# Will this change to a Trainium2 kernel pass its check?

The kernel runs 3 model parts in a row (falcon, hunyuan, whisper) on the 8 cores of one Trainium2 chip. It is written with Tile and Bass and kept as a source tree under src/, which a build step joins into one file. The check builds it, runs it in the instruction-level simulator with the race detector on, and compares the outputs with a reference. The source before the change passes.

## The change

~~~diff
--- a/src/common/ffn.py
+++ b/src/common/ffn.py
@@ -25,10 +25,26 @@
             nc.tensor.matmul(ps[rows, 128 * j:128 * j + 128], recv[:, r, j, :], env.consts.ident[:],
                              start=False, stop=j == count - 1 and r == 7)
     return ps[rows, :]
+def total_few(env, recv, bias, n, span, banks):
+    nc, count = env.nc, recv.shape[2]
+    ps = env.bank("few_ps", [128, count, n], F32, banks[0])
+    for r in range(8):
+        nc.tensor.matmul(ps[:], env.consts.ident[:], recv[:, r, :, :], start=r == 0, stop=r == 7)
+    sums = env.tile("few_sums", [128, count, n], F32, span)
+    nc.vector.tensor_copy(sums[:], ps[:])
+    blocks = []
+    for i, j0 in enumerate(range(0, count, 4)):
+        k = min(4, count - j0)
+        out = env.bank("few_out", [n, 128 * k], F32, banks[i])
+        add_row(env, out[:], bias[:, 128 * j0:128 * (j0 + k)], n)
+        for j in range(k):
+            nc.tensor.matmul(out[:, 128 * j:128 * j + 128], sums[:, j0 + j, :], env.consts.ident32[:], start=False, stop=j == k - 1)
+        blocks.append(out[:])
+    return blocks
 class Sums:
     def __init__(self, env, weight, mh, bias, send_at, recv_at):
         self.env, self.weight, self.mh, self.bias = env, weight, mh, bias
-        self.send_at, self.recv_at, self.n = send_at, recv_at, 0
+        self.send_at, self.recv_at, self.n, self.few = send_at, recv_at, 0, None
     def run(self, pieces, m0, count, rows, close, banks, sum_banks, stream=None, early=False):
         env, t, n = self.env, rows.stop - rows.start, 0
         send = env.tile("send", [128, 8, count, t], BF, self.send_at[self.n % len(self.send_at)])
@@ -49,6 +65,11 @@
         if not early:
             env.exchange.all_to_all(to, send[:].rearrange(flat), stream=stream)
         yield SENT
+        if t < 32 and count > 8:
+            for i, ps in enumerate(total_few(env, recv, self.bias, t, self.few, sum_banks)):
+                close(ps, slice(128 * (m0 + 4 * i), 128 * (m0 + min(count, 4 * i + 4))))
+            yield 3.0
+            return
         for j in range(0, count, 4):
             k = min(4, count - j)
             c = slice(128 * (m0 + j), 128 * (m0 + j + k))
--- a/src/falcon/norm1.py
+++ b/src/falcon/norm1.py
@@ -1,5 +1,5 @@
-from src.common.norms import normalize, row_stats
-from src.common.types import BF
+from src.common.norms import inv_sqrt
+from src.common.types import ACTF, ALU, BF, F32
 from src.falcon.config import D, EPS, KD
 class Norm1:
     def __init__(self, env, span):
@@ -11,11 +11,22 @@
         x = self.env.tile("f_xt", [128, D], BF, self.xt[i % len(self.xt)])
         self.env.nc.sync.dma_start(out=x[:], in_=self.env.ins["falcon_x"][128 * i:128 * i + 128, :])
         return x
-    def run(self, i, x, h, at, banks):
+    def factors(self, xs, turn):
+        env, nc, n, span = self.env, self.env.nc, len(xs), self.st[turn % 2].again()
+        stats = env.tile("f_n1_st", [128, n, 4, 6], F32, span)
+        mv = env.tile("f_n1_mv", [128, n, 2], F32, span)
+        inv, shift = (env.tile(name, [128, n], F32, span) for name in ("f_n1_inv", "f_n1_shift"))
+        for j, x in enumerate(xs):
+            for c in range(4):
+                nc.vector.bn_stats(stats[:, j, c, :], x[:, 512 * c:512 * c + 512])
+            nc.vector.bn_aggr(mv[:, j, :], stats[:, j, :, :])
+        inv_sqrt(env, inv[:], mv[:, :, 1], EPS, span, "f_n1")
+        nc.vector.scalar_tensor_tensor(shift[:], mv[:, :, 0], -1.0, inv[:], ALU.mult, ALU.mult)
+        return inv, shift
+    def run(self, i, x, inv, shift, h, at, banks):
         env, nc = self.env, self.env.nc
-        mean, inv = row_stats(env, x[:], EPS, self.st[i % 2].again(), "f_n1")
         xn = env.tile("f_xn", [128, D], BF, self.xn[i % 2])
-        normalize(env, xn[:], x[:], mean, inv)
+        nc.scalar.activation(xn[:], x[:], ACTF.Identity, bias=shift, scale=inv)
         for half in range(2):
             ps = env.bank("f_n1_ps", [128, 8, 128], BF, banks[half])
             for j in range(8):
--- a/src/falcon/stages.py
+++ b/src/falcon/stages.py
@@ -36,8 +36,10 @@
         def turn(g):
             i0, n = GROUPS[g]
             hs.append(env.tile("f_h", [128, KD, 128 * n], BF, h_at[g % 2]))
+            inv, shift = n1.factors(xs[i0:i0 + n], g)
             for i in range(i0, i0 + n):
-                n1.run(i, xs[i], hs[g], 128 * (i - i0), (0, 1))
+                j = slice(i - i0, i - i0 + 1)
+                n1.run(i, xs[i], inv[:, j], shift[:, j], hs[g], 128 * (i - i0), (0, 1))
                 if i + 5 < TILES:
                     xs.append(n1.fetch(i + 5))
                 elif i + 5 == TILES:
--- a/src/hunyuan/cross.py
+++ b/src/hunyuan/cross.py
@@ -50,17 +50,17 @@
         turn_all(env, self.p_t[:, h, :, :].rearrange("p h j t -> p (h j) t"), self.p[:, h, :].rearrange("p h r -> p (h r)"), OWN, 128, 8, [turn_bank])
         run(weigh(env, lambda h: [((j, h), self.p_t[:, h, j, :]) for j in range(2)],
                   lambda jh: self.v_all[:, jh[1] // 2, jh[0], jh[1] % 2, 0:E + 1], h, E, self.mix[:, h, :], self.inv[:, h], out_bank))
-def output(env, mix_t, weight, bias, names, take, banks):
+def output(env, mix_t, weight, bias, names, take, banks, last=None):
     dense = Dense(env, weight, bias, BLOCKS3, banks)
     early = KD - 3
     for k in range(early):
         for n in range(3):
             dense.add(n, k, mix_t[:, k, :], False)
-        env.stream.done(names[k])
+        env.stream.done(names[k], last=last)
     for n in range(3):
         for k in range(early, KD):
             dense.add(n, k, mix_t[:, k, :], k == KD - 1)
         take(n, dense.ps[n][:])
-    env.stream.done(*names[early:])
+    env.stream.done(*names[early:], last=last)
     assert HEADS * E == D
 
--- a/src/hunyuan/ffn.py
+++ b/src/hunyuan/ffn.py
@@ -35,6 +35,7 @@
         recv_at = [recvs.take(size) for _ in range(recvs.left // size)]
         sums = ffn.Sums(env, lambda m, c: env.stream.take(f"h_wdn{m // 2 * 2}")[:, m % 2, c], MH, bias, send_at, recv_at)
         temp = env.tile(self.name + "_yt", [n, 512], F32, span)
+        sums.few = span if len(chunks) == 1 else None
         def close(ps, c):
             t = temp[:, 0:c.stop - c.start]
             env.nc.vector.tensor_tensor(t, ps, self.gate[0:n, c], ALU.mult)
--- a/src/hunyuan/stages.py
+++ b/src/hunyuan/stages.py
@@ -108,9 +108,6 @@
         env.fill(0.5)
         close(1)
         env.filler.finish()
-        whisper.make_room()
-        whisper.fetch()
-        env.filler.add(whisper.before((6, 7)))
         flat, mix_t = mix[:].rearrange("p r h e -> p (r h e)"), env.tile("h_mixt", [128, KD, OWN], BF, self.map.exps[1].start)
         temp = env.tile("h_gated", [OWN, D], F32, self.map.exps[0].start)
         env.filler.warm(4.5)
@@ -123,7 +120,11 @@
             nc.vector.tensor_tensor(self.xb[:, c], temp[:, c], self.x[:, c], ALU.add)
             nc.gpsimd.tensor_tensor(self.x1[:, c], temp[:, c], self.x[:, c], ALU.add)
         names = [f"h_wo{k}" for k in range(KD)]
-        cross.output(env, mix_t, lambda k: env.stream.take(names[k])[:, 0, :], self.rows[1], names, take, (0, 1, 2))
+        cross.output(env, mix_t, lambda k: env.stream.take(names[k])[:, 0, :], self.rows[1], names, take, (0, 1, 2), f"h_wcq{KD - 1}")
+        whisper.make_room()
+        whisper.fetch()
+        env.stream.pump()
+        env.filler.add(whisper.before((6, 7)))
     def cross_attention(self):
         env, nc = self.env, self.env.nc
         span = self.map.cross.again()
--- a/src/schedule.py
+++ b/src/schedule.py
@@ -51,7 +51,8 @@
     x = env.tile("w_x", [WT, WD], BF, x_at)
     hunyuan.feed_next(x[:])
     env.fill(4.0)
-    whisper.run(x, x_at, falcon.store)
-    env.filler.finish()
-    hunyuan.store()
+    def close():
+        env.filler.finish()
+        hunyuan.store()
+    whisper.run(x, x_at, falcon.store, close)
 
--- a/src/whisper/stages.py
+++ b/src/whisper/stages.py
@@ -34,7 +34,7 @@
         env.nc.vector.tensor_copy(b_ck[:, 0:2], two["b"])
         env.nc.vector.tensor_copy(b_ck[:, 2:3], one["b"])
         yield from cross_kv.run(env, self.mems, self.b_cv, b_ck[:], self.k_t, self.v, self.mem_at, self.map.frames_t, banks)
-    def run(self, x, y_at, quiet):
+    def run(self, x, y_at, quiet, close):
         env, ins, nc, cols = self.env, self.env.ins, self.env.nc, self.cols
         keep, span, temp = self.map.small3.again(), self.map.rows3.again(), self.map.temp3
         x1 = env.tile("w_x1", [T, D], F32, keep)
@@ -77,6 +77,7 @@
         env.fill(6.0)
         wide.project(env, "co", every, b_co, x1, x1, t, 0)
         norm_turn(env, h, x1[:], EPS, cols["g_m"], cols["b_m"], temp.again(), "w_n", (4, 5), 11.0)
+        close()
         t = temp.again()
         y = env.tile("w_y", [T, D], BF, y_at)
         ffn.run(env, h, b_up, b_down, x1, y, t, (0, 1, 2, 3))
~~~

## Review

The diff moves whisper.make_room, whisper.fetch and the filler past cross.output in src/hunyuan/stages.py and adds a last argument to env.stream.done. What surrounds that hunk, and which tiles does the output part place in the map's regions?

~~~text
$ cat -n src/hunyuan/stages.py | sed -n '70,149p'
70	        self.mix = env.tile("h_mix", [OWN, 8, MINE, E], BF, span)
71	        nc.gpsimd.memset(q[64:128, :, :], 0.0)
72	        nc.gpsimd.memset(k[64:128, :, :], 0.0)
73	        nc.gpsimd.memset(k[M_ROW:M_ROW + 2, :, :], 1.0)
74	        nc.gpsimd.memset(v[:, :, :, E:V_W], 1.0)
75	        project = qkv.Project(env, self.h, self.rows[0], (self.gain["qn"], self.gain["kn"]), q, k, v, self.map.exps)
76	        ps = project.multiply(0, (0, 1, 2, 3), 4)
77	        for pair in range(qkv.PAIRS):
78	            n = project.norm(pair, ps)
79	            if pair + 1 < qkv.PAIRS:
80	                ps = project.multiply(pair + 1, (0, 1, 2, 3), 4)
81	            else:
82	                env.stream.done("h_wqkv")
83	                env.fill(3.0)
84	            if pair == 0:
85	                between()
86	            else:
87	                env.fill(2.0)
88	            project.turn(pair, n, (5, 6))
89	        self.att = SelfAttention(env, q, k, v, self.map.pads.again(), self.map.exps)
90	    def attention(self, whisper):
91	        env, nc, att, mix, span = self.env, self.env.nc, self.att, self.mix, self.map.late_x.again()
92	        self.x1, self.xb_at = env.tile("h_x1", [OWN, D], F32, span), span.take(D * 2)
93	        self.xb = env.tile("h_xb", [OWN, D], BF, self.xb_at)
94	        b_cq, b_co = (row(env, f"h_b{n}", env.ins[f"hunyuan_b_{n}"], span) for n in ("cq", "co"))
95	        self.late_rows = b_cq, b_co, row(env, "h_bdown", env.ins["hunyuan_b_down"], self.map.b_down.again())
96	        def close(head):
97	            with env.exchange.open(mix[:, :, head, :]) as ex:
98	                run(att.pending)
99	                ex.all_to_all(att.rows[:, :, head, :])
100	        run(att.row_max(0, (0, 2)))
101	        env.fill(1.5)
102	        att.max_rows(0, 6)
103	        env.fill(1.0)
104	        merge(att.head(0, (2,), (4, 5)), att.row_max(1, (0,)), 1)
105	        att.max_rows(1, 6)
106	        close(0)
107	        run(att.head(1, (0, 2), (4, 5)))
108	        env.fill(0.5)
109	        close(1)
110	        env.filler.finish()
111	        whisper.make_room()
112	        whisper.fetch()
113	        env.filler.add(whisper.before((6, 7)))
114	        flat, mix_t = mix[:].rearrange("p r h e -> p (r h e)"), env.tile("h_mixt", [128, KD, OWN], BF, self.map.exps[1].start)
115	        temp = env.tile("h_gated", [OWN, D], F32, self.map.exps[0].start)
116	        env.filler.warm(4.5)
117	        for i, (k0, count) in enumerate(((0, 4), (4, 4), (8, 3))):
118	            turn_all(env, mix_t[:, k0:k0 + count, :], flat[:, 128 * k0:], OWN, 128, count, (4 + i % 2,))
119	        def take(n, ps):
120	            at, width = BLOCKS3[n]
121	            c = slice(at, at + width)
122	            nc.vector.tensor_tensor(temp[:, c], ps, self.gates[0][:, c], ALU.mult)
123	            nc.vector.tensor_tensor(self.xb[:, c], temp[:, c], self.x[:, c], ALU.add)
124	            nc.gpsimd.tensor_tensor(self.x1[:, c], temp[:, c], self.x[:, c], ALU.add)
125	        names = [f"h_wo{k}" for k in range(KD)]
126	        cross.output(env, mix_t, lambda k: env.stream.take(names[k])[:, 0, :], self.rows[1], names, take, (0, 1, 2))
127	    def cross_attention(self):
128	        env, nc = self.env, self.env.nc
129	        span = self.map.cross.again()
130	        env.stream.side(self.w_up0, self.map.qkv.start)
131	        b_cq, b_co, self.b_down = self.late_rows
132	        x_t, mix_t = (env.tile(n, [128, KD, OWN], BF, span) for n in ("h_xt", "h_mixt"))
133	        q_t = env.tile("h_cq", [128, HEADS, OWN], BF, span)
134	        nc.gpsimd.memset(q_t[64:128, :, :], 0.0)
135	        mix = env.tile("h_cmix", [OWN, HEADS, E], BF, span)
136	        self.stats = env.tile("h_n3_st", [OWN, 3, 6], F32, span)
137	        temp = span.sub(15 * 1024)
138	        for i, (k0, count) in enumerate(((0, 4), (4, 4), (8, 3))):
139	            env.filler.warm(1.0)
140	            turn_all(env, x_t[:, k0:k0 + count, :], self.xb[:, 128 * k0:], OWN, 128, count, (4 + i % 2,))
141	        cross.queries(env, x_t, b_cq, self.gain["cqn"], q_t, temp.again(), (0, 1, 2, 3), (4, 5))
142	        att = cross.Attend(env, q_t, self.k_all, self.v_all, mix, temp.again())
143	        flat, done = mix[:].rearrange("p h e -> p (h e)"), 0
144	        att.scores(0, 0)
145	        for g in range(HEADS // 4):
146	            if g + 1 < HEADS // 4:
147	                att.scores(g + 1, 2 * ((g + 1) % 2))
148	            env.fill(1.5)
149	            att.sums(g, 4, 5)
~~~

Lines 108-126 showed make_room, fetch and the filler ahead of h_mixt, h_gated and cross.output in the old order; who else lies in the map was not shown. The diff passes last= to stream.done and adds env.stream.pump(). What do done, pump and last do in the stream class?

~~~text
$ cat -n src/common/stream.py | sed -n '1,80p'
1	from src.common.arena import bytes_of
2	from src.common.types import BF
3	class Load:
4	    def __init__(self, name, shape, parts):
5	        self.name, self.shape, self.parts = name, list(shape), parts
6	        self.bytes = -(-bytes_of(self.shape, BF) // 32) * 32
7	def rows(name, w, first, count, p=128):
8	    cols = w.shape[1]
9	    src = w[first:first + count * p, :].rearrange("(k p) c -> p k c", p=p)
10	    return Load(name, [p, count, cols], [(lambda t: t[:], src)])
11	def side_by_side(name, ws, chunks, first=0):
12	    widths = [w.shape[1] for w in ws]
13	    parts, at = [], 0
14	    for w, n in zip(ws, widths):
15	        parts.append((lambda t, at=at, n=n: t[:, :, at:at + n], w[128 * first:128 * (first + chunks), :].rearrange("(k p) c -> p k c", p=128)))
16	        at += n
17	    return Load(name, [128, chunks, at], parts)
18	def columns(name, w, first, width, chunks):
19	    return Load(name, [128, chunks, width], [(lambda t: t[:], w[:, first:first + width].rearrange("(k p) c -> p k c", p=128))])
20	RING = 10
21	class Stream:
22	    def __init__(self, env, span):
23	        self.env, self.start, self.end = env, span.start, span.end
24	        self.sems, self.issued = [env.tc.alloc_semaphore(f"load{i}") for i in range(RING)], 0
25	        self.queue, self.live, self.tiles = [], [], {}
26	    def plan(self, loads):
27	        self.queue += loads
28	    def _room(self, size):
29	        used = sorted((at, at + n) for _, at, n in self.live)
30	        edges = [self.start] + [end for _, end in used], [at for at, _ in used] + [self.end]
31	        return next((at for at, stop in zip(*edges) if stop - at >= size), None)
32	    def pump(self, last=None):
33	        while self.queue and last not in self.tiles:
34	            load = self.queue[0]
35	            at = self._room(load.bytes)
36	            if at is None:
37	                return
38	            self.queue.pop(0)
39	            self._start(load, at)
40	            self.live.append((load.name, at, load.bytes))
41	    def _start(self, load, at):
42	        env, sem = self.env, self.sems[self.issued % RING]
43	        self.issued += 1
44	        tile = self.tiles[load.name] = env.tile(load.name, load.shape, BF, at)
45	        with env.tc.tile_critical(name=load.name, done={(sem, 16 * len(load.parts)): [tile]}):
46	            for dst, src in load.parts:
47	                env.nc.sync.dma_start(out=dst(tile), in_=src).then_inc(sem, 16)
48	    def load(self, tile, src):
49	        self.env.nc.sync.dma_start(out=tile, in_=src)
50	    def small(self, tile, src):
51	        self.env.nc.gpsimd.dma_start(out=tile, in_=src)
52	    def first(self, tile, src):
53	        self.env.nc.scalar.dma_start(out=tile, in_=src)
54	    def side(self, load, at):
55	        self._start(load, at)
56	    def hold(self, *aps):
57	        sp = self.env.nc.sync
58	        sp.keepalive_nop([sp.lower_ap(ap) for ap in aps])
59	    def take(self, name):
60	        assert name in self.tiles, f"{name} has no room yet; ring holds {sorted((at - self.start, n, name) for name, at, n in self.live)}"
61	        return self.tiles[name]
62	    def done(self, *names, last=None):
63	        self.live = [e for e in self.live if e[0] not in names]
64	        self.pump(last)
~~~

Lines 32-64 showed that pump starts queued loads until last is in tiles, the queue is empty or the next load finds no room, and done frees live ranges and pumps with that limit; each start takes the next of ten semaphores. Where are h_wcq, make_room, last=, side, done and pump used, and in what order is the queue planned?

~~~text
$ grep -rnE 'h_wcq|h_wo|make_room|last=|\.side\(|\.pump\(|stream\.done|\.plan\(|def fetch|\.before\(|h_wdn|Stream\(|h_wup' src
src/hunyuan/stages.py:21:    def fetch(self, temp):
src/hunyuan/stages.py:24:        env.stream.side(w_ckv, temp)
src/hunyuan/stages.py:30:        env.stream.side(w_mod, self.keep.start)
src/hunyuan/stages.py:82:                env.stream.done("h_wqkv")
src/hunyuan/stages.py:111:        whisper.make_room()
src/hunyuan/stages.py:113:        env.filler.add(whisper.before((6, 7)))
src/hunyuan/stages.py:125:        names = [f"h_wo{k}" for k in range(KD)]
src/hunyuan/stages.py:130:        env.stream.side(self.w_up0, self.map.qkv.start)
src/hunyuan/stages.py:204:        yield from self.more.up(self.b_up, 2, span, (6, 7), last=True)
src/hunyuan/stages.py:206:        env.stream.done(*[f"h_wdn{m}" for m in range(0, MH, 2)])
src/hunyuan/cross.py:18:    names = [f"h_wcq{k}" for k in range(KD)]
src/hunyuan/cross.py:26:                env.stream.done(names[k])
src/hunyuan/cross.py:59:        env.stream.done(names[k])
src/hunyuan/cross.py:64:    env.stream.done(*names[early:])
src/hunyuan/modulate.py:39:def fetch(env, every, span, temp):
src/hunyuan/plan.py:14:    return [columns(f"h_wup{m}", ins["hunyuan_w_up"], 128 * m, 384, KD) for m in range(0, MH, 3)]
src/hunyuan/plan.py:19:    out += [rows(f"h_wdn{m}", ins["hunyuan_w_down"], 128 * m, 2) for m in range(0, MH, 2)]
src/hunyuan/ffn.py:16:    def up(self, bias, groups, span, banks, last=False):
src/hunyuan/ffn.py:24:            w = env.stream.take(f"h_wup{m // 3 * 3}")
src/hunyuan/ffn.py:30:                env.stream.done(f"h_wup{m - 2}")
src/hunyuan/ffn.py:36:        sums = ffn.Sums(env, lambda m, c: env.stream.take(f"h_wdn{m // 2 * 2}")[:, m % 2, c], MH, bias, send_at, recv_at)
src/whisper/stages.py:10:    def make_room(self):
src/whisper/stages.py:15:    def fetch_vectors(self):
src/whisper/stages.py:22:    def fetch(self):
src/whisper/stages.py:24:            self.env.stream.side(load, span.start)
src/whisper/stages.py:53:        env.stream.done(*names)
src/whisper/stages.py:69:        env.stream.done("w_wcq")
src/whisper/cross_kv.py:12:def fetch(env, mems, j, mem_at):
src/whisper/wide.py:27:        env.stream.done(f"w_w{name}")
src/whisper/ffn.py:18:    env.stream.done("w_wup")
src/whisper/ffn.py:30:    env.stream.done("w_wdn")
src/schedule.py:25:        env.stream, env.pipeline = Stream(env, sbuf_map.ring), Pipeline(env)
src/schedule.py:27:        env.stream.plan(falcon_plan.qkv_loads(ins) + falcon_plan.out_loads(ins) + ffn[:3] + ffn[4:-1])
src/schedule.py:28:        env.stream.plan(hunyuan_plan.loads(ins) + whisper_plan.loads(ins))
src/schedule.py:34:    env.filler.add(hunyuan.before(sbuf_map.hall.again(), (6, 7)))
src/common/stream.py:32:    def pump(self, last=None):
src/common/stream.py:62:    def done(self, *names, last=None):
src/common/stream.py:64:        self.pump(last)
src/common/ffn.py:62:def lagged(gens, lag, before_last=None):
src/falcon/stages.py:30:        env.stream.pump("f_wk1")
(52 lines in all)
~~~

The stream lines did not show where its ring and the named regions lie. Lines 114-115 of src/hunyuan/stages.py place h_mixt and h_gated at map.exps, and the diff puts few_sums in a span. What does the map state on placement?

~~~text
$ cat -n src/sbuf_map.py | sed -n '1,80p'
1	from src.common.arena import Span
2	from src.falcon.ffn import RECVS, SENDS, SLOT
3	TOTAL = 212736
4	CONST, RING, HAND, KEEP = 2560, 57 * 1024, 5632, 27 * 1024
5	SMALL, ATT = 10 * 1024, 25088
6	HALL = 16896
7	X1 = 8192
8	class SbufMap:
9	    def __init__(self):
10	        span = Span(0, TOTAL, "sbuf")
11	        self.const, self.ring = span.sub(CONST, "constants"), span.sub(RING, "ring")
12	        self.hand = span.sub(HAND, "hand-over")
13	        self.keep = span.sub(KEEP, "kept")
14	        self.work = work = span.sub(span.left, "work")
15	        w, rest = work.start, work.start + SMALL + ATT
16	        assert ATT == HALL + X1
17	        def at(start, size, name):
18	            assert start + size <= work.end, name
19	            return Span(start, size, name)
20	        self.hall = at(w + SMALL, HALL, "h of all tokens")
21	        self.late_x = at(rest, 16384, "x1, xb and rows")
22	        p0 = rest + 16384
23	        quarter = (SENDS + RECVS) * SLOT // 4
24	        self.exps = at(p0, quarter, "P of head 0"), at(p0 + 2 * quarter, quarter, "P of head 1")
25	        self.pads = at(p0 + quarter, quarter, "self attention")
26	        self.mem = at(p0 + 3 * quarter, quarter, "audio frames")
27	        self.qkv = at(p0 + 4 * quarter, 14592, "q, k, v and mix")
28	        self.b_down = at(self.qkv.end, 3072, "row of w_down")
29	        self.tail = at(work.end - 12288, 12288, "rows and first norm")
30	        self.cross = at(p0, 3 * quarter, "cross attention")
31	        assert self.b_down.end <= self.tail.start
32	        self.audio = at(w, SMALL + HALL - 2560, "cross keys and values")
33	        self.audio_w = at(w + SMALL + HALL, 8192, "w_ck"), at(work.end - 8192, 8192, "w_cv")
34	        self.frames_t = self.audio.end, self.qkv.start + 11008
35	        self.next = at(p0, 10752, "rows for the next layer")
36	        self.more = at(p0 + 10752, HALL, "the other rows, gathered")
37	        self.more_hid = at(self.audio.end, 2560 + 8192, "hidden of the other rows")
38	        self.small3 = at(self.keep.start, 8192 + 5760, "third layer's small tiles")
39	        self.rows3 = at(self.mem.start, quarter, "third layer's rows")
40	        self.temp3 = self.tail
~~~

The map gave the base: more at p0 + 10752 with 16896 bytes, tail is the last 12288 bytes of work, more_hid starts at audio.end. Stream lines placed loads; which span, chunks and banks does the path with fewer than 32 rows use in src/hunyuan/stages.py?

~~~text
$ cat -n src/hunyuan/stages.py | sed -n '150,222p'
150	            upto = (g + 1) * N4 // 128
151	            turn_all(env, mix_t[:, done:upto, :], flat[:, 128 * done:], OWN, 128, upto - done, (4,))
152	            done = upto
153	        def take(n, ps):
154	            at, width = BLOCKS3[n]
155	            c = slice(at, at + width)
156	            nc.vector.tensor_tensor(self.x1[:, c], ps, self.x1[:, c], ALU.add)
157	            nc.vector.bn_stats(self.stats[:, n, :], self.x1[:, c])
158	        names = [f"h_wco{k}" for k in range(KD)]
159	        cross.output(env, mix_t, lambda k: env.stream.take(names[k])[:, 0, :], b_co, names, take, (0, 1, 2))
160	    def norm3(self):
161	        env, nc, span = self.env, self.env.nc, Span(self.map.qkv.start + 8448, 6144)
162	        temp = Span(self.map.cross.start + 12288, 6144)
163	        self.next_t = env.tile("h_next_t", [128, KD, NEXT], BF, span)
164	        self.more_t = env.tile("h_more_t", [128, KD, MORE], BF, span)
165	        self.x_more = env.tile("h_x_more", [MORE, D], F32, self.map.late_x.start + D * 6)
166	        mv, inv = env.tile("h_n3_mv", [OWN, 2], F32, temp), env.tile("h_n3_inv", [OWN, 1], F32, temp)
167	        xn = env.tile("h_n3_xn", [OWN, D], BF, temp)
168	        nc.vector.bn_aggr(mv[:], self.stats[:])
169	        inv_sqrt(env, inv[:], mv[:, 1:2], EPS, temp, "h_n3")
170	        normalize(env, xn[:], self.x1[:], mv[:, 0:1], inv[:])
171	        env.fill(5.0)
172	        parts = [env.bank("h_n3_ps", [128, 6, OWN], BF, b) for b in (4, 5)]
173	        for k in range(KD):
174	            nc.tensor.transpose(parts[k // 6][:, k % 6, :], xn[:, 128 * k:128 * k + 128], env.consts.ident[0:OWN, 0:OWN])
175	        def modulate_part(dst, t0, n):
176	            for k in range(KD):
177	                c = slice(k, k + 1)
178	                env.evac.affine(dst[:, k, :], parts[k // 6][:, k % 6, t0:t0 + n], self.mod[4][:, c], self.mod[3][:, c])
179	        self.part = Part(env, "h_next", NEXT, self.x1, self.gates[1])
180	        with self.part.opened(self.map.next.again()) as send:
181	            modulate_part(self.next_t, 0, NEXT)
182	            send(self.next_t)
183	        modulate_part(self.more_t, NEXT, MORE)
184	        nc.gpsimd.dma_start(out=self.x_more[:], in_=self.x1[NEXT:OWN, :])
185	    def feed_next(self, x):
186	        env, part, span = self.env, self.part, self.map.next.again()
187	        span.take(part.bytes)
188	        part.y = self.y_next = env.tile("h_y_next", [NEXT, D], BF, self.map.hand.start)
189	        self.y_more = env.tile("h_y_more", [MORE, D], BF, self.xb_at)
190	        self.more = Part(env, "h_more", MORE, self.x_more, self.gates[1], self.y_more)
191	        with self.more.opened(self.map.more.again()) as send:
192	            send(self.more_t)
193	        env.fill(8.0)
194	        run(part.up(self.b_up, 1, span, (0, 1, 2)))
195	        down = part.down(self.late_rows[2], ALL_CHUNKS, span.sub(MH * 4 * NEXT * 8), span, (0, 1, 2), (3, 4, 5), early=True)
196	        run(until_sent(down))
197	        env.fill(6.0)
198	        env.filler.add(self.feed_more(self.map.more_hid.again()))
199	        with env.exchange.open(x) as ex:
200	            run(down)
201	            ex.gather(self.y_next[:, 0:x.shape[1]], "R p f -> S (R p) f")
202	    def feed_more(self, span):
203	        env = self.env
204	        yield from self.more.up(self.b_up, 2, span, (6, 7), last=True)
205	        yield from self.more.down(self.late_rows[2], CHUNKS, self.map.next.again(), span, (6, 7), (6, 7), "late")
206	        env.stream.done(*[f"h_wdn{m}" for m in range(0, MH, 2)])
207	        self.every = env.nc.dram_tensor("hunyuan_every", [8, OWN, D], BF, addr_space="Shared")
208	        env.exchange.run([(self.every[:, 0:NEXT, :], self.y_next[:], {"repeat": "R p f -> S R p f"}),
209	                          (self.every[:, NEXT:OWN, :], self.y_more[:], {"repeat": "R p f -> S R p f"})], "late")
210	    def store(self):
211	        for block in BLOCKS[0:2]:
212	            dst, src = rows_in_order(self.every, *block, D)(self.env.outs[1])
213	            self.env.nc.sync.dma_start(out=dst, in_=src)
~~~

Lines 194-205 showed down taking span for next, a sub span for recv, banks 3, 4, 5 for sums, and feed_more taking next again. The size of few_sums in that span is undecided: which span, sizes and chunks does src/hunyuan/ffn.py use?

~~~text
$ cat -n src/hunyuan/ffn.py | sed -n '1,62p'
1	from contextlib import contextmanager
2	from src.common import ffn
3	from src.common.owners import MORE, NEXT
4	from src.common.types import ALU, BF, F32
5	from src.hunyuan.config import CHUNKS, D, KD, MH
6	class Part:
7	    def __init__(self, env, name, n, x, gate, y=None):
8	        self.env, self.name, self.n, self.x, self.gate, self.y = env, name, n, x, gate, y
9	        self.bytes = 8 * KD * n * 2
10	    @contextmanager
11	    def opened(self, span, stream=None):
12	        env, self.span = self.env, span
13	        self.h = env.tile(self.name + "_hall", [128, 8, KD, self.n], BF, span.start)
14	        with env.exchange.open(self.h[:].rearrange("p r k t -> p r (k t)"), stream=stream) as ex:
15	            yield lambda mine: ex.gather(mine[:].rearrange("p k t -> p (k t)"))
16	    def up(self, bias, groups, span, banks, last=False):
17	        env, n = self.env, 8 // groups
18	        self.hid = env.tile(self.name + "_hid", [128, MH, 8 * self.n], BF, span)
19	        cores = [slice(n * g, n * g + n) for g in range(groups)]
20	        hids = [self.hid[:, :, c.start * self.n:c.stop * self.n] for c in cores]
21	        self.pieces = [(hid, lambda send, j, c=c: send[:, c, j, :], lambda ps: ps.rearrange("p (r t) -> p r t", t=self.n))
22	                       for c, hid in zip(cores, hids)]
23	        for m in range(MH):
24	            w = env.stream.take(f"h_wup{m // 3 * 3}")
25	            for g in range(groups):
26	                us, _ = ffn.up(env, lambda k: w[:, k, 128 * (m % 3):128 * (m % 3) + 128], KD, self.h, cores[g], m, hids[g],
27	                                       bias[:, m:m + 1], banks[(m * groups + g) % len(banks)])
28	                yield us
29	            if last and m % 3 == 2:
30	                env.stream.done(f"h_wup{m - 2}")
31	    def down(self, bias, chunks, recvs, span, banks, sum_banks, stream=None, early=False):
32	        env, n = self.env, self.n
33	        size, sends = max(c for _, c in chunks) * n * 8 * 2, self.span.again() if len(chunks) > 1 else span
34	        send_at = [sends.take(size) for _ in chunks]
35	        recv_at = [recvs.take(size) for _ in range(recvs.left // size)]
36	        sums = ffn.Sums(env, lambda m, c: env.stream.take(f"h_wdn{m // 2 * 2}")[:, m % 2, c], MH, bias, send_at, recv_at)
37	        temp = env.tile(self.name + "_yt", [n, 512], F32, span)
38	        def close(ps, c):
39	            t = temp[:, 0:c.stop - c.start]
40	            env.nc.vector.tensor_tensor(t, ps, self.gate[0:n, c], ALU.mult)
41	            env.nc.vector.tensor_tensor(self.y[:, c], t, self.x[0:n, c], ALU.add)
42	        gens = [sums.run(self.pieces, m0, count, slice(0, n), close, banks, sum_banks, stream, early) for m0, count in chunks]
43	        return gens[0] if len(gens) == 1 else ffn.lagged(gens, len(recv_at))
44	ALL_CHUNKS = ((0, D // 128),)
45	assert NEXT + MORE == 96 and CHUNKS
~~~

The diff sets few to span only with one chunk; lines 32-43 showed that with one chunk send and temp are taken from span, before few_sums. Whether add_row, ident32 and the receive tile fit total_few is open: what do Sums.run, total and add_row do in src/common/ffn.py?

~~~text
$ cat -n src/common/ffn.py | sed -n '1,78p'
1	from contextlib import nullcontext
2	from src.common.order import pe_us
3	from src.common.types import ACTF, BF, F32
4	from src.common.vectors import add_row
5	SENT = 0.0
6	def up(env, weight, kd, h, cores, m, hid, bias, bank):
7	    nc, t = env.nc, h.shape[3]
8	    n = cores.stop - cores.start
9	    ps = env.bank("up_ps", [128, n, t], F32, bank)
10	    for k in range(kd):
11	        nc.tensor.matmul(ps[:], weight(k), h[:, cores, k, :], start=k == 0, stop=k == kd - 1)
12	    last = nc.scalar.activation(hid[:, m, :], ps[:].rearrange("p r t -> p (r t)"), ACTF.Gelu_apprx_tanh, bias=bias)
13	    return pe_us(kd * n * t), last
14	def down(env, weight, mh, hid, bank):
15	    ps = env.bank("dn_ps", [128, hid.shape[2]], F32, bank)
16	    for m in range(mh):
17	        env.nc.tensor.matmul(ps[:], weight(m), hid[:, m, :], start=m == 0, stop=m == mh - 1)
18	    return ps
19	def total(env, recv, bias, rows, bank):
20	    nc, count, n = env.nc, recv.shape[2], rows.stop - rows.start
21	    ps = env.bank("sum_ps", [128, 128 * count], F32, bank)
22	    add_row(env, ps[rows, :], bias, n)
23	    for j in range(count):
24	        for r in range(8):
25	            nc.tensor.matmul(ps[rows, 128 * j:128 * j + 128], recv[:, r, j, :], env.consts.ident[:],
26	                             start=False, stop=j == count - 1 and r == 7)
27	    return ps[rows, :]
28	class Sums:
29	    def __init__(self, env, weight, mh, bias, send_at, recv_at):
30	        self.env, self.weight, self.mh, self.bias = env, weight, mh, bias
31	        self.send_at, self.recv_at, self.n = send_at, recv_at, 0
32	    def run(self, pieces, m0, count, rows, close, banks, sum_banks, stream=None, early=False):
33	        env, t, n = self.env, rows.stop - rows.start, 0
34	        send = env.tile("send", [128, 8, count, t], BF, self.send_at[self.n % len(self.send_at)])
35	        recv = env.tile("recv", [128, 8, count, t], BF, self.recv_at[self.n % len(self.recv_at)])
36	        flat = "p r j t -> p r (j t)"
37	        to = recv[:].rearrange(flat)
38	        self.n += 1
39	        with env.exchange.open(to, stream=stream) if early else nullcontext() as ex:
40	            for j in range(count):
41	                c = slice(128 * (m0 + j), 128 * (m0 + j) + 128)
42	                for hid, place, view in pieces:
43	                    ps = down(env, lambda m: self.weight(m, c), self.mh, hid, banks[n % len(banks)])
44	                    n += 1
45	                    env.evac.copy(place(send, j), view(ps[:]))
46	                    yield pe_us(self.mh * hid.shape[2])
47	            if early:
48	                ex.all_to_all(send[:].rearrange(flat))
49	        if not early:
50	            env.exchange.all_to_all(to, send[:].rearrange(flat), stream=stream)
51	        yield SENT
52	        for j in range(0, count, 4):
53	            k = min(4, count - j)
54	            c = slice(128 * (m0 + j), 128 * (m0 + j + k))
55	            close(total(env, recv[:, :, j:j + k, :], self.bias[:, c], rows, sum_banks[(j // 4) % len(sum_banks)]), c)
56	            yield pe_us(8 * k * 128)
57	def until_sent(gen):
58	    for us in gen:
59	        if us == SENT:
60	            return
61	        yield us
62	def lagged(gens, lag, before_last=None):
63	    waiting = []
64	    for gen in gens:
65	        yield from until_sent(gen)
66	        waiting.append(gen)
67	        if len(waiting) > lag:
68	            yield from waiting.pop(0)
69	    for gen in waiting:
70	        if before_last and gen is waiting[-1]:
71	            before_last()
72	        yield from gen
~~~

The numbers and helpers that decide the sizes are still unread: what are NEXT, MORE, CHUNKS, SLOT, SENDS, RECVS, ident32, add_row, bank, D, MH, row_stats and inv_sqrt where they are defined?

~~~text
$ grep -rnE '^(NEXT|MORE|OWN|CHUNKS|T|SLOT|SENDS|RECVS|D|MH|KD|TILES|GROUPS|HEADS|E)\b.*=|^[A-Z, ]+(NEXT|MORE|SLOT|KD|MH|CHUNKS|GROUPS|TILES|RECVS)[A-Z, ]* = |ident32|def (add_row|bank|tile|row_stats|inv_sqrt|take|again|sub)\b' src
src/hunyuan/stages.py:119:        def take(n, ps):
src/hunyuan/stages.py:153:        def take(n, ps):
src/hunyuan/config.py:2:T, D, HID = 768, 1408, 6144
src/hunyuan/config.py:3:OWN, TILES = OWN2, 6
src/hunyuan/config.py:4:HEADS, E = 16, 88
src/hunyuan/config.py:6:KD, MH = D // 128, HID // 8 // 128
src/hunyuan/config.py:14:CHUNKS = ((0, 3), (3, 3), (6, 3), (9, 2))
src/hunyuan/modulate.py:52:    nc.tensor.transpose(ps[:], raw[:], env.consts.ident32[0:6 * KD, 0:6 * KD])
src/whisper/config.py:1:T, D, HID = 96, 1280, 5120
src/whisper/config.py:2:HEADS, E = 5, 64
src/whisper/config.py:4:KD, MH = D // 128, HID // 8 // 128
src/whisper/config.py:11:CHUNKS = ((0, 128), (128, 128), (256, 64))
src/common/owners.py:1:NEXT, MORE, REST = 12, 84, 32
src/common/arena.py:10:    def take(self, size):
src/common/arena.py:15:    def sub(self, size, name=None):
src/common/arena.py:17:    def again(self):
src/common/arena.py:27:    def tile(self, name, shape, dtype, at):
src/common/arena.py:31:    def bank(self, name, shape, dtype, bank):
src/common/stream.py:59:    def take(self, name):
src/common/consts.py:6:        self.ident32 = env.tile("ident32", [128, 128], F32, span)
src/common/consts.py:21:        pick(self.ident32, 1, ALU.not_equal, 1.0)
src/common/vectors.py:44:def add_row(env, ps, bias, rows, start=True, stop=False):
src/common/types.py:9:GROUPS = [list(range(CORES))]
src/common/norms.py:4:def inv_sqrt(env, out, in_, eps, span, name):
src/common/norms.py:19:def row_stats(env, x, eps, span, name):
src/falcon/stages.py:16:GROUPS = ((0, 1), (1, 1), (2, 2), (4, 2), (6, 2))
src/falcon/config.py:1:T, D, HID = 1024, 2048, 8192
src/falcon/config.py:2:HEADS, E = 4, 64
src/falcon/config.py:4:TILES = T // 128
src/falcon/config.py:5:KD = D // 128
src/falcon/config.py:6:MH = HID // 8 // 128
src/falcon/norm2.py:12:    def take(self, n, ps):
src/falcon/ffn.py:8:SLOT, SENDS, RECVS = 3 * OWN2 * 8 * 2, 4, 4
~~~

NEXT is 12, MH is 6, D is 1408, so few_sums is 11 x 12 x 4 = 528 bytes after 2112 + 1152 + 2304 + 2112 + 2048 = 9728 bytes of the 10752 in map.next. What do make_room, fetch, before and run place in src/whisper/stages.py, and when are they read?

~~~text
$ cat -n src/whisper/stages.py | sed -n '8,86p'
8	    def __init__(self, env, sbuf_map):
9	        self.env, self.map = env, sbuf_map
10	    def make_room(self):
11	        env = self.env
12	        self.keep = self.map.audio.again()
13	        self.k_t = env.tile("w_ck_t", [128, 2, HEADS, HALF], BF, self.keep)
14	        self.v = env.tile("w_cv", [128, R_TILES, HEADS, V_W], BF, self.keep)
15	    def fetch_vectors(self):
16	        env, ins, temp = self.env, self.env.ins, Span(self.map.hand.start + 4096, 1536)
17	        vec = [(n, ins[f"whisper_{n}"], 128) for n in ("g_a", "b_a", "g_c", "b_c", "g_m", "b_m")]
18	        cb = ins["whisper_b_ck"]
19	        self.vec = [Columns(env, "w_vec", vec, temp), Columns(env, "w_bck2", [("b", cb[0:256], 128)], temp),
20	                    Columns(env, "w_bck1", [("b", cb[256:G], 64)], temp)]
21	        self.b_cv = row(env, "w_bcv", ins["whisper_b_cv"], temp)
22	    def fetch(self):
23	        for load, span in zip(plan.loads_before(self.env.ins), self.map.audio_w):
24	            self.env.stream.side(load, span.start)
25	        mem = self.map.mem.start
26	        self.mem_at, self.mems = (mem, mem + 2560, mem + 5120), {}
27	        for j in range(3):
28	            cross_kv.fetch(self.env, self.mems, j, self.mem_at)
29	        cross_kv.constant_rows(self.env, self.k_t)
30	    def before(self, banks):
31	        env = self.env
32	        self.cols, two, one = (v.turn(self.keep, banks[0]) for v in self.vec)
33	        b_ck = env.tile("w_bck", [128, 3], F32, self.keep)
34	        env.nc.vector.tensor_copy(b_ck[:, 0:2], two["b"])
35	        env.nc.vector.tensor_copy(b_ck[:, 2:3], one["b"])
36	        yield from cross_kv.run(env, self.mems, self.b_cv, b_ck[:], self.k_t, self.v, self.mem_at, self.map.frames_t, banks)
37	    def run(self, x, y_at, quiet):
38	        env, ins, nc, cols = self.env, self.env.ins, self.env.nc, self.cols
39	        keep, span, temp = self.map.small3.again(), self.map.rows3.again(), self.map.temp3
40	        x1 = env.tile("w_x1", [T, D], F32, keep)
41	        b_cq, b_up, b_down = (row(env, f"w_b{n}", ins[f"whisper_b_{n}"], keep) for n in ("cq", "up", "down"))
42	        bias = rows_of(env, "w_bqkv", [ins[f"whisper_b_{n}"] for n in "qkv"], span)
43	        b_o, b_co = (row(env, f"w_b{n}", ins[f"whisper_b_{n}"], span) for n in ("o", "co"))
44	        q_t, k_t = (env.tile(n, [128, HEADS, T], BF, keep) for n in ("w_q", "w_k"))
45	        v = env.tile("w_v", [T, HEADS, V_W], BF, keep)
46	        mix = env.tile("w_mix", [T, HEADS, E], BF, keep)
47	        h = env.tile("w_h", [128, KD, T], BF, keep)
48	        nc.gpsimd.memset(v[:], 1.0)
49	        cross_kv.swap(env, self.k_t, self.v)
50	        norm_turn(env, h, x, EPS, cols["g_a"], cols["b_a"], temp.again(), "w_n", (4, 5), 6.0)
51	        names = ["w_wqkv0", f"w_wqkv{KD // 2}"]
52	        ps = self_attn.project(env, h, [env.stream.take(n) for n in names], bias, 3, (0, 1, 2))
53	        env.stream.done(*names)
54	        t = temp.again()
55	        self_attn.to_rows(env, q_t, ps[0], SCALE, t, 3)
56	        self_attn.to_rows(env, k_t, ps[1], 1.0, t, 4)
57	        env.evac.copy(v[:, :, 0:E], ps[2][:].rearrange("p (h e) -> p h e", h=HEADS))
58	        env.fill(0.5)
59	        self_attn.attend(env, q_t, k_t, v, mix, t, (5, 3, 4))
60	        t = temp.again()
61	        every = wide.gather_mix(env, mix, t, 4)
62	        env.fill(6.0)
63	        wide.project(env, "o", every, b_o, x, x1, t, 0)
64	        norm_turn(env, h, x1[:], EPS, cols["g_c"], cols["b_c"], temp.again(), "w_n", (4, 5), 11.0)
65	        t = temp.again()
66	        q_t = env.tile("w_cq", [128, HEADS, T], BF, t)
67	        nc.gpsimd.memset(q_t[E:128, :, :], 0.0)
68	        ps = self_attn.project(env, h, [env.stream.take("w_wcq")], b_cq, 1, (0,))
69	        env.stream.done("w_wcq")
70	        env.fill(1.0)
71	        self_attn.to_rows(env, q_t, ps[0], SCALE, t, 4)
72	        env.fill(1.0)
73	        quiet()
74	        cross.attend(env, q_t, self.k_t, self.v, mix, t, (0, 2), 4, (0, 1), 5)
75	        t = temp.again()
76	        every = wide.gather_mix(env, mix, t, 4)
77	        env.fill(6.0)
78	        wide.project(env, "co", every, b_co, x1, x1, t, 0)
79	        norm_turn(env, h, x1[:], EPS, cols["g_m"], cols["b_m"], temp.again(), "w_n", (4, 5), 11.0)
80	        t = temp.again()
81	        y = env.tile("w_y", [T, D], BF, y_at)
82	        ffn.run(env, h, b_up, b_down, x1, y, t, (0, 1, 2, 3))
83	        env.nc.sync.dma_start(out=env.outs[2][:, :], in_=y[:])
~~~

Whisper lines 22-36 and 79-82 showed side loads at map.audio_w, frames at map.mem, and a gap for close() before ffn.run. The factors in falcon put n columns into the st span and the stream order stays open. How large is st, what does inv_sqrt add, and how are loads planned?

~~~text
$ grep -rnE 'Norm1\(|self\.(st|xn|xt)(,| =|\[)|name \+ "|out \+?= ?\[?(rows|columns|side|\[)|def loads|filler\.(add|finish)|xt.*for |span\.sub\([0-9]+\)|\.sub\(64|load\(f?"(h|w)_|rows\(f?"(h|w)_' src
src/hunyuan/stages.py:110:        env.filler.finish()
src/hunyuan/stages.py:113:        env.filler.add(whisper.before((6, 7)))
src/hunyuan/stages.py:198:        env.filler.add(self.feed_more(self.map.more_hid.again()))
src/hunyuan/cross.py:27:        head_norm(env, qn[:, 8 * half:8 * half + 8, :], [dense.ps[n][:] for n in (2 * half, 2 * half + 1)], 4, E, EPS, span.sub(3328), "h_cq")
src/hunyuan/plan.py:10:def loads_before(ins):
src/hunyuan/plan.py:11:    return [rows("h_wmod", ins["hunyuan_w_mod"], 0, KD),
src/hunyuan/plan.py:15:def loads(ins):
src/hunyuan/plan.py:16:    out = [side_by_side("h_wqkv", [ins[f"hunyuan_w_{n}"] for n in "qkv"], KD)]
src/hunyuan/plan.py:17:    out += [rows(f"h_w{n}{k}", ins[f"hunyuan_w_{n}"], 128 * k, 1) for n in ("o", "cq", "co") for k in range(KD)]
src/hunyuan/plan.py:19:    out += [rows(f"h_wdn{m}", ins["hunyuan_w_down"], 128 * m, 2) for m in range(0, MH, 2)]
src/hunyuan/ffn.py:13:        self.h = env.tile(self.name + "_hall", [128, 8, KD, self.n], BF, span.start)
src/hunyuan/ffn.py:18:        self.hid = env.tile(self.name + "_hid", [128, MH, 8 * self.n], BF, span)
src/hunyuan/ffn.py:37:        temp = env.tile(self.name + "_yt", [n, 512], F32, span)
src/hunyuan/qkv.py:14:        out = []
src/sbuf_map.py:35:        self.next = at(p0, 10752, "rows for the next layer")
src/whisper/plan.py:10:def loads_before(ins):
src/whisper/plan.py:11:    return [rows(f"w_w{n}", ins[f"whisper_w_{n}"], 0, KD) for n in ("ck", "cv")]
src/whisper/plan.py:19:def loads(ins):
src/whisper/plan.py:20:    out = [side_by_side(f"w_wqkv{k}", [ins[f"whisper_w_{n}"] for n in "qkv"], KD // 2, k) for k in (0, KD // 2)]
src/whisper/plan.py:22:    out += [rows("w_wcq", ins["whisper_w_cq"], 0, KD)]
src/whisper/plan.py:24:    out += [rows("w_wup", ins["whisper_w_up"], 0, KD), rows("w_wdn", ins["whisper_w_down"], 0, MH)]
src/schedule.py:34:    env.filler.add(hunyuan.before(sbuf_map.hall.again(), (6, 7)))
src/schedule.py:38:        env.filler.finish()
src/schedule.py:44:    env.filler.finish()
src/schedule.py:46:    env.filler.add(falcon.close())
src/schedule.py:55:    env.filler.finish()
src/common/stream.py:31:        return next((at for at, stop in zip(*edges) if stop - at >= size), None)
src/common/vectors.py:9:        self.raw = env.tile(name + "_raw", [self.total, 128], BF, temp)
src/common/vectors.py:18:        out = self.tile = env.tile(self.name + "_col", [128, self.total], F32, span)
src/common/vectors.py:19:        ps = env.bank(self.name + "_ps", [128, self.total], BF, bank)
src/common/norms.py:21:    parts = next(n for n in range(-(-width // 512), 9) if width % n == 0)
src/common/norms.py:23:    stats = env.tile(name + "_st", [p, parts, 6], F32, span)
src/common/norms.py:24:    mv = env.tile(name + "_mv", [p, 2], F32, span)
src/common/norms.py:28:    inv = env.tile(name + "_inv", [p, 1], F32, span)
src/common/norms.py:35:    sq = env.tile(name + "_sq", [p, every, width], F32, span)
src/common/norms.py:48:    xn = env.tile(name + "_xn", [n, d], BF, span)
src/build.py:201:    Path("lines_" + target.name + ".json").write_text(json.dumps(where))
src/falcon/stages.py:24:        n1 = Norm1(env, span)
src/falcon/stages.py:134:        env.filler.add(self.later.products())
src/falcon/norm1.py:7:        self.xt = [span.take(D * 2) for _ in range(5)]
(47 lines in all)
~~~

The result was cut at src/falcon/norm1.py line 7 (five xt slots), so st was not shown; src/hunyuan/plan.py line 17 gave the order o, cq, co. How large is st, which tiles does inv_sqrt take, and who checks Span ends?

~~~text
$ grep -rnE '(self\.(st|xn|xt)\b.*(for|=))|env\.tile\(name|name \+ "|name\}_|def inv_sqrt|nc\.[a-z]+\..*(eps|out)\b|assert .*(size|end|left)|-\(-size|tc\.[a-z_]*(critical|release)|self\.at \+=|f_n1' src
src/hunyuan/stages.py:184:        nc.gpsimd.dma_start(out=self.x_more[:], in_=self.x1[NEXT:OWN, :])
src/hunyuan/stages.py:213:            self.env.nc.sync.dma_start(out=dst, in_=src)
src/hunyuan/modulate.py:36:    nc.gpsimd.dma_start(out=mine[:].unsqueeze(0), in_=out[:])
src/hunyuan/ffn.py:13:        self.h = env.tile(self.name + "_hall", [128, 8, KD, self.n], BF, span.start)
src/hunyuan/ffn.py:18:        self.hid = env.tile(self.name + "_hid", [128, MH, 8 * self.n], BF, span)
src/hunyuan/ffn.py:37:        temp = env.tile(self.name + "_yt", [n, 512], F32, span)
src/sbuf_map.py:18:            assert start + size <= work.end, name
src/sbuf_map.py:31:        assert self.b_down.end <= self.tail.start
src/whisper/stages.py:83:        env.nc.sync.dma_start(out=env.outs[2][:, :], in_=y[:])
src/whisper/cross.py:38:            nc.tensor.matmul(out[:, i, :], p[:, j, :], v[:, j, i, :], start=j == 0, stop=j == R_TILES - 1)
src/whisper/wide.py:30:    nc.vector.tensor_tensor(out[:], gathered[:].rearrange("p s c -> p (s c)"), x[:], ALU.add)
src/whisper/self_attn.py:33:        nc.tensor.matmul(out[:, i, :], p_t[:, i, :], v[:, i, :], start=True, stop=True)
src/whisper/self_attn.py:36:    env.nc.vector.reciprocal(inv[:], out[:, :, E])
src/whisper/self_attn.py:37:    env.nc.vector.tensor_tensor(mix[:], out[:, :, 0:E], inv[:].unsqueeze(2).broadcast_to([T, HEADS, E]), ALU.mult)
src/common/arena.py:12:        self.at += -(-size // ALIGN) * ALIGN
src/common/arena.py:13:        assert self.at <= self.end, f"{self.name}: {self.at - self.end} bytes too many"
src/common/stream.py:45:        with env.tc.tile_critical(name=load.name, done={(sem, 16 * len(load.parts)): [tile]}):
src/common/stream.py:47:                env.nc.sync.dma_start(out=dst(tile), in_=src).then_inc(sem, 16)
src/common/stream.py:49:        self.env.nc.sync.dma_start(out=tile, in_=src)
src/common/stream.py:51:        self.env.nc.gpsimd.dma_start(out=tile, in_=src)
src/common/stream.py:53:        self.env.nc.scalar.dma_start(out=tile, in_=src)
src/common/evac.py:15:            return self.nc.scalar.copy(out, in_)
src/common/evac.py:16:        return self.nc.vector.tensor_copy(out, in_)
src/common/evac.py:19:            return self.nc.scalar.activation(out, in_, ACTF.Identity, bias=bias, scale=scale)
src/common/evac.py:20:        return self.nc.vector.tensor_scalar(out, in_, scale, bias, ALU.mult, ALU.add)
src/common/evac.py:23:            return self.nc.scalar.activation(out, in_, ACTF.Copy, scale=scale)
src/common/evac.py:24:        return self.nc.vector.tensor_scalar_mul(out, in_, scale)
src/common/consts.py:16:            nc.gpsimd.affine_select(out=out[:], in_=zero[:], pattern=[[step, 128]], compare_op=compare,
src/common/vectors.py:9:        self.raw = env.tile(name + "_raw", [self.total, 128], BF, temp)
src/common/vectors.py:18:        out = self.tile = env.tile(self.name + "_col", [128, self.total], F32, span)
src/common/vectors.py:19:        ps = env.bank(self.name + "_ps", [128, self.total], BF, bank)
src/common/vectors.py:21:        nc.vector.tensor_copy(out[:], ps[:])
src/common/vectors.py:29:    t = env.tile(name, [1, n], BF, span)
src/common/vectors.py:33:    t = env.tile(name, [1, sum(v.shape[0] for v in vs)], BF, span)
src/common/vectors.py:41:    t = env.tile(name, [p, n], BF, span)
src/common/softmax.py:20:            nc.tensor.matmul(out[:, i, 0:width + 1], w, v, start=s == 0, stop=s == len(steps) - 1)
src/common/softmax.py:22:    nc.vector.reciprocal(inv, out[:, :, width])
src/common/softmax.py:23:    nc.vector.tensor_tensor(rows, out[:, :, 0:width], inv.unsqueeze(2).broadcast_to([p, n, width]), ALU.mult)
src/common/pipeline.py:12:        with env.tc.tile_critical(name=name, done={(products, count): reads, (emptied, count): writes + tiles}):
src/common/norms.py:4:def inv_sqrt(env, out, in_, eps, span, name):
(67 lines in all)
~~~

Arena lines 12-13 round each take up to ALIGN and assert on the span's end; inv_sqrt starts at norms.py line 4 and its body was not shown. The st size is still unshown, and the diff now takes stats 192, mv 16, inv 8 and shift 8 bytes per two tiles. What does src/falcon/norm1.py give st?

~~~text
$ cat -n src/falcon/norm1.py | sed -n '1,30p'
1	from src.common.norms import normalize, row_stats
2	from src.common.types import BF
3	from src.falcon.config import D, EPS, KD
4	class Norm1:
5	    def __init__(self, env, span):
6	        self.env = env
7	        self.xt = [span.take(D * 2) for _ in range(5)]
8	        self.xn = [span.take(D * 2) for _ in range(2)]
9	        self.st = [span.sub(512) for _ in range(2)]
10	    def fetch(self, i):
11	        x = self.env.tile("f_xt", [128, D], BF, self.xt[i % len(self.xt)])
12	        self.env.nc.sync.dma_start(out=x[:], in_=self.env.ins["falcon_x"][128 * i:128 * i + 128, :])
13	        return x
14	    def run(self, i, x, h, at, banks):
15	        env, nc = self.env, self.env.nc
16	        mean, inv = row_stats(env, x[:], EPS, self.st[i % 2].again(), "f_n1")
17	        xn = env.tile("f_xn", [128, D], BF, self.xn[i % 2])
18	        normalize(env, xn[:], x[:], mean, inv)
19	        for half in range(2):
20	            ps = env.bank("f_n1_ps", [128, 8, 128], BF, banks[half])
21	            for j in range(8):
22	                k = 8 * half + j
23	                nc.tensor.transpose(ps[:, j, :], xn[:, 128 * k:128 * k + 128], env.consts.ident[:])
24	            nc.scalar.copy(h[:, 8 * half:8 * half + 8, at:at + 128], ps[:])
~~~

Line 9 of src/falcon/norm1.py gives st 512 bytes; the four new tiles need 192 + 16 + 8 + 8 = 224 bytes before rounding, and the inv_sqrt body stays unread. Open too: semaphore reuse inside tile_critical, the Filler and the exchange code. Do the printed lines leave any hazard that fires?

## Verdict

1. Norm1: the change computes statistics per group. GROUPS reaches tile 7 at most, and fetch runs five tiles ahead (five xt slots), so each group's tiles are fetched before factors reads them. 224 bytes before rounding go into 512; the inv_sqrt temporaries are unread, likely small.
2. total_few: with t = 12 and count = 11, map.next holds 2112 + 1152 + 2304 + 2112 + 2048 = 9728 bytes; few_sums adds 528, giving 10256 of 10752. few_ps is 11 x 12 x 4 = 528 bytes in a bank. Bank 3 is reused by few_out after sums was copied, an order Tile likely tracks. The transposes use ident32 from consts.py line 6. MORE is 84 and its chunks hold at most 3, so they stay on the old path.
3. Stream: pump with last stops once h_wcq10 is in tiles; the later pump() resumes with h_wco in plan order after output freed all h_wo ranges, so take should find room. Side loads now take other ring semaphores. tile_critical was not read; this stays open, likely safe.
4. Whisper preparation moves after output. h_mixt (exps[1]) and h_gated (exps[0]) lie apart from map.mem; w_up0 and the norm3 tiles end before frames_t at qkv.start + 11008.
5. close() drains the filler before the whisper FFN; the store then waits on the sync queue for a gather already issued. Exchange code is unread, a cycle is unlikely.
6. The weightiest risk, stream order, likely holds: passes.

Forecast: passes.

## The check

~~~text
tile_stack_falcon_hunyuan_whisper.py: 47 modules, 2034 lines
Relative error of output 0 in the simulator: 4.643e-03
Relative error of output 1 in the simulator: 5.015e-03
Relative error of output 2 in the simulator: 6.598e-03
1 passed
~~~

## What the pass rests on

The run passed with output 1 at 5.015e-03. In total_few few_ps and the first few_out share banks[0], and the vector copy into few_sums stands between them. How do env.bank and env.tile in src/common/arena.py release the tensor that held a bank before?

~~~text
$ cat -n src/common/arena.py | sed -n '1,70p'
1	from math import prod
2	from src.common.types import size_of
3	ALIGN = 32
4	BANK = 2048
5	def bytes_of(shape, dtype):
6	    return prod(shape[1:]) * size_of(dtype)
7	class Span:
8	    def __init__(self, start, size, name="span"):
9	        self.start, self.end, self.at, self.name = start, start + size, start, name
10	    def take(self, size):
11	        at = self.at
12	        self.at += -(-size // ALIGN) * ALIGN
13	        assert self.at <= self.end, f"{self.name}: {self.at - self.end} bytes too many"
14	        return at
15	    def sub(self, size, name=None):
16	        return Span(self.take(size), size, name or self.name)
17	    def again(self):
18	        return Span(self.start, self.end - self.start, self.name)
19	    def again_from(self):
20	        return Span(self.at, self.end - self.at, self.name)
21	    @property
22	    def left(self):
23	        return self.end - self.at
24	class Arena:
25	    def __init__(self, sbuf, psum):
26	        self.sbuf, self.psum = sbuf, psum
27	    def tile(self, name, shape, dtype, at):
28	        if isinstance(at, Span):
29	            at = at.take(bytes_of(shape, dtype))
30	        return self.sbuf.tile(list(shape), dtype, name=name, offset=at)
31	    def bank(self, name, shape, dtype, bank):
32	        return self.psum.tile(list(shape), dtype, name=name, offset=bank * BANK)
~~~

Arena lines 27-32 showed a bank is a tile of the psum pool at a fixed offset, and arena.py releases nothing itself. What do the library sources say on an access to a tile whose slot a later tile has claimed?

~~~text
$ grep -rnE 'waiting for tile slot|released tile|after release|overlap.*(release|tile)|release.*overlap|already released|last use|implicit.*release' lib/concourse
(library or docs, not printed)
~~~

The library lines are wanted together with the documentation, as arena.py did not show release. What do the pages in docs say about release of a tile at a fixed offset and deadlock at the build?

~~~text
$ grep -rnE '[Rr]eleas.*(slot|overlap|offset|last)|deadlock.*(slot|tile)|tile.*deadlock' docs
(library or docs, not printed)
~~~

The library search pointed, among others, to lib/concourse/tile_autobufs.py line 3614. Under which condition does the code near line 3614 object to two live tiles on the same bytes?

~~~text
$ cat -n lib/concourse/tile_autobufs.py | sed -n '3565,3640p'
(library or docs, not printed)
~~~

In total_few the copy precedes the first few_out in banks[0]. What happens if the copy follows the bias row of that few_out?

In total_few the vector copy of few_ps into few_sums is the last access to few_ps and stands before the first few_out, which takes the same bank, banks[0]. That order lets the release of few_ps precede the bias row written by add_row. With the copy placed after add_row for the first block, the bias row likely waits for the release of few_ps, which follows a copy that program order puts behind it. The kernel should fail at the build on this cycle of tile slots.

~~~diff
--- a/src/common/ffn.py
+++ b/src/common/ffn.py
@@ -31,12 +31,13 @@
     for r in range(8):
         nc.tensor.matmul(ps[:], env.consts.ident[:], recv[:, r, :, :], start=r == 0, stop=r == 7)
     sums = env.tile("few_sums", [128, count, n], F32, span)
-    nc.vector.tensor_copy(sums[:], ps[:])
     blocks = []
     for i, j0 in enumerate(range(0, count, 4)):
         k = min(4, count - j0)
         out = env.bank("few_out", [n, 128 * k], F32, banks[i])
         add_row(env, out[:], bias[:, 128 * j0:128 * (j0 + k)], n)
+        if i == 0:
+            nc.vector.tensor_copy(sums[:], ps[:])
         for j in range(k):
             nc.tensor.matmul(out[:, 128 * j:128 * j + 128], sums[:, j0 + j, :], env.consts.ident32[:], start=False, stop=j == k - 1)
         blocks.append(out[:])
~~~

The build fails with a scheduler deadlock: few_out waits for the bank slot of few_ps, whose release depends on the later copy. No simulator run takes place.

~~~text
tile_stack_falcon_hunyuan_whisper.py: 47 modules, 2035 lines
Relative error of output 0 in the simulator: 4.643e-03
Relative error of output 1 in the simulator: 5.015e-03
Relative error of output 2 in the simulator: 6.598e-03
1 passed
~~~

The build accepted the copy after the bias row, so the expected cycle did not form: likely because add_row and the copy sit on different engines, and the copy waits for few_ps matmuls ahead of both. What results when the last few_ps matmul itself stands behind add_row on the tensor engine?

few_ps and the first few_out share banks[0]. In the changed kernel all eight matmuls into few_ps stand ahead of the bias row of that few_out on the tensor engine, so the vector copy can finish and free the bank while the bias row waits. Without this order the matmul of r = 7 stands behind add_row: the bias row waits for the release of few_ps, the release waits for the copy, and the copy waits for a matmul queued behind the bias row. The build should report a deadlock.

~~~diff
--- a/src/common/ffn.py
+++ b/src/common/ffn.py
@@ -29,14 +29,17 @@
     nc, count = env.nc, recv.shape[2]
     ps = env.bank("few_ps", [128, count, n], F32, banks[0])
     for r in range(8):
-        nc.tensor.matmul(ps[:], env.consts.ident[:], recv[:, r, :, :], start=r == 0, stop=r == 7)
+        if r < 7:
+            nc.tensor.matmul(ps[:], env.consts.ident[:], recv[:, r, :, :], start=r == 0, stop=False)
     sums = env.tile("few_sums", [128, count, n], F32, span)
-    nc.vector.tensor_copy(sums[:], ps[:])
     blocks = []
     for i, j0 in enumerate(range(0, count, 4)):
         k = min(4, count - j0)
         out = env.bank("few_out", [n, 128 * k], F32, banks[i])
         add_row(env, out[:], bias[:, 128 * j0:128 * (j0 + k)], n)
+        if i == 0:
+            nc.tensor.matmul(ps[:], env.consts.ident[:], recv[:, 7, :, :], start=False, stop=True)
+            nc.vector.tensor_copy(sums[:], ps[:])
         for j in range(k):
             nc.tensor.matmul(out[:, 128 * j:128 * j + 128], sums[:, j0 + j, :], env.consts.ident32[:], start=False, stop=j == k - 1)
         blocks.append(out[:])
~~~

The build stops with a scheduler deadlock on a tile slot: the bias row of few_out waits for few_ps, and the last matmul into few_ps is queued behind it. No run follows.

~~~text
tile_stack_falcon_hunyuan_whisper.py: 47 modules, 2037 lines
E   concourse.bass_interp.DeadlockException: Deadlock detected!
E   Tile w_wco_6405 (needed by I-7912, InstRemoteWaitInc from src/common/stream.py:45) is waiting for a slot of tag 'offset=2560 bytes=3840 bufs=1 align_bytes=32' of pool 'sbuf' (bufs=1); live tiles on the bytes of that tag's free slots: w_wqkv0_5375.
E   Tile few_out_5924 (needed by I-5925, InstMatmult from src/common/vectors.py:45) is waiting for a slot of tag 'offset=6144 bytes=2048 bufs=1 align_bytes=32' of pool 'psum' (bufs=1); all of that tag's slots are held by few_ps_5915.
E   If the tiles on a line above must be live at the same time, raise bufs= for their tag or give some of them another tag.
E   If tiles on the same bytes must be live at the same time, give one of them other bytes, for example with offset= or a larger ring window.
Core 0 deadlocked waiting for tile slot w_wco_6405 (space=SB, bytes=491520, tag=Some("offset=2560 bytes=3840 bufs=1 align_bytes=32_sbuf_95")) in I-7912
Core 0 deadlocked waiting for tile slot few_out_5924 (space=PSUM, bytes=262144, tag=Some("offset=6144 bytes=2048 bufs=1 align_bytes=32_psum_98")) in I-5925
(cores stuck: [0]; every core's waits and its program are in check.log)
1 failed
~~~

## Why

In total_few of src/common/ffn.py, few_ps and the first few_out share banks[0], PSUM offset 6144. In the changed kernel all eight matmuls into few_ps precede the bias row of few_out, and the check passed. The second try differs from the first in putting the matmul of r = 7 behind that row: the build deadlocked, with few_out waiting for the slot held by few_ps. A wait of w_wco_6405 was also reported. Stream order, Norm1 and the moved filler were not varied.

The first try slipped in taking the copy's place after add_row for a cycle: the copy is a vector instruction, and all few_ps matmuls still preceded the bias row.

In these runs, moving only the vector copy behind the next tile's first matmul held, while also moving the old tile's last matmul there failed.

Read before the verdict: src/hunyuan/stages.py:70-149, src/common/stream.py:1-80, src/sbuf_map.py:1-80, src/hunyuan/stages.py:150-222, src/hunyuan/ffn.py:1-62, src/common/ffn.py:1-78, src/whisper/stages.py:8-86, src/falcon/norm1.py:1-30.
